# Will this change to a Trainium2 kernel pass its check?

The kernel runs 3 model parts in a row (ast, sdxl, stablelm) on the 8 cores of one Trainium2 chip. It is written with Tile and Bass and kept as a source tree under src/, which a build step joins into one file. The check builds it, runs it in the instruction-level simulator with the race detector on, and compares the outputs with a reference. The source before the change passes.

## The change

~~~diff
--- a/src/common/attend.py
+++ b/src/common/attend.py
@@ -66,6 +66,7 @@
                 self.row(0, 0)
             else:
                 rest.step(name)
+        scores(2)
         self.block(0, 0, 0)
         self.row(0, 1)
         self.block(0, 0, 1)
@@ -78,9 +79,8 @@
         scores(2)
         self.block(0, 2, 0)
         meanwhile()
-        scores(2)
         self.block(0, 2, 1)
-        meanwhile()
+        scores(2)
         self.row(1)
         scores(2)
         for u in range(1, last):
@@ -278,7 +278,7 @@
             ins = nc.tensor.transpose(out[:, tb * P : (tb + 1) * P], mixn.ap[:, tb, :], k.ident[:])
         m = k.pe.tick(ins)
         mixn.give(k.pe)
-        self.place(u, m, out, slice(0, UNIT), self.turn_bank, u >= self.last - 2)
+        self.place(u, m, out, slice(0, UNIT), self.turn_bank, u >= self.last - 1)
         self.after_unit(u)
     def block_turn(self, blocks, bank, done):
         k, nc, u = self.k, self.k.nc, self.last
--- a/src/common/qkv.py
+++ b/src/common/qkv.py
@@ -14,14 +14,16 @@
     p.q_marks = {}
     p.got.pop("v", None)
     banks = [k.arena.banks[i] for i in s.kq_banks]
+    flat_free = [(k.pe, k.pe.at), ex.left("sum")]
     for slots, got in GROUPS:
         if got in hooks:
             hooks[got]()
         if not got:
             own(k, p, s, banks)
-            spread(k, p, slots[0], [(tally, mark) for _, tally, mark in p.h_ready])
+            spread(k, p, slots[0], [*flat_free, *((tally, mark) for _, tally, mark in p.h_ready)])
             continue
-        k.warm(s.warm, k.arena.banks[7])
+        if got != "die_b":
+            k.warm(s.warm, k.arena.banks[5])
         tally, mark = p.got[got]
         tally.wait(T, mark)
         spread(k, p, slots[0], [(tally, mark)])
@@ -59,12 +61,10 @@
             ins = T.matmul(bank.ap[:, :OWN], lhsT=w[:, b * P : (b + 1) * P], rhs=p.hTq[:, 0, c, :], start=n == 0, stop=n == last)
     k.pe.tick(ins)
 def spread(k, p, slot, ready):
-    if slot == 0:
-        ready = [*ready, k.exchange.left("sum")]
     for tally, mark in ready:
-        tally.wait(k.nc.vector, mark)
-    k.dve.tick(k.nc.vector.tensor_copy(p.h_flat[:, :, slot * OWN : (slot + 1) * OWN], p.hTq[:, slot]))
-    p.flat_mark = k.dve.at
+        tally.wait(k.nc.gpsimd, mark)
+    k.pool.tick(k.nc.gpsimd.tensor_copy(p.h_flat[:, :, slot * OWN : (slot + 1) * OWN], p.hTq[:, slot]))
+    p.flat_mark = k.pool.at
 def block(k, p, s, b, slots, bank):
     w = k.stream.use(f"{s.layer}_kq")
     a, z = slots[0], slots[-1] + 1
@@ -114,7 +114,7 @@
         units, bank, w = s.heads.units, k.arena.banks[s.v_banks[n]], k.stream.use(f"{s.layer}_v")
         out, middle = bank.ap[:, : units * HEAD], s.chunks // 2
         if half == 0:
-            k.dve.wait(nc.tensor, p.flat_mark)
+            k.pool.wait(nc.tensor, p.flat_mark)
             bank.claim(nc.tensor)
         for c in range(middle * half, s.chunks if half else middle):
             h = p.h_flat[:, c, n * P : (n + 1) * P]
--- a/src/sdxl/self_attention.py
+++ b/src/sdxl/self_attention.py
@@ -18,8 +18,8 @@
     share(k, p, norm, y0, lambda: k.warm(11, k.arena.banks[1]), buffer=p.hTq)
     p.ones = zero_row(k, p.Q)
     k.warm(1, k.arena.banks[5])
-    k.stream.window(13, k.exchange.left("die_b"))
     kqv(k, p, Split("sdxl", HEADS, CHUNKS, BANKS, START, LATER))
+    k.stream.window(13, k.exchange.left("k"))
 def out(k, p, y0):
     nc, ex = k.nc, k.exchange
     bias, banks = p.wide_of("b_o"), k.arena.banks[0:4]
~~~

## Review

The diff moves the h_flat copies in src/common/qkv.py from the vector engine to gpsimd, changes the sum wait and skips one warm call. Which tallies, tiles and banks do kqv, own, spread and block use?

~~~text
$ cat -n src/common/qkv.py | sed -n '1,80p'
1	from src.common.dims import ACTF, ALU, DIE, HEAD, OWN, P, UNIT
2	from src.common.heads import far_plan
3	GROUPS = (((0,), None), ((1,), "pair_a"), ((2,), "die_a"), ((3,), "die_b"))
4	V_CHUNKS = 3
5	class Split:
6	    def __init__(self, layer, heads, chunks, banks, start, later=(), q_on_act=False, bias=None, warm=0):
7	        self.layer, self.heads, self.chunks, self.bias, self.warm, units = layer, heads, chunks, bias, warm, heads.units
8	        self.kq_banks, self.v_banks, self.half_banks = banks
9	        self.start, self.later, self.q_on_act = start, later, q_on_act
10	        self.contents = [("k", u) for u in range(units)] + [("q", u) for u in range(units)]
11	        self.k_blocks = (units + 1) // 2
12	def kqv(k, p, s, hooks={}):
13	    units, ex, T, pool = s.heads.units, k.exchange, k.nc.tensor, k.nc.gpsimd
14	    p.q_marks = {}
15	    p.got.pop("v", None)
16	    banks = [k.arena.banks[i] for i in s.kq_banks]
17	    for slots, got in GROUPS:
18	        if got in hooks:
19	            hooks[got]()
20	        if not got:
21	            own(k, p, s, banks)
22	            spread(k, p, slots[0], [(tally, mark) for _, tally, mark in p.h_ready])
23	            continue
24	        k.warm(s.warm, k.arena.banks[7])
25	        tally, mark = p.got[got]
26	        tally.wait(T, mark)
27	        spread(k, p, slots[0], [(tally, mark)])
28	        last = slots is GROUPS[-1][0]
29	        if last:
30	            for eng in (k.nc.vector, k.nc.scalar):
31	                for sent in map(ex.sent, ("k0", "k")):
32	                    sent.wait(eng, sent.at)
33	        for b in range(s.k_blocks):
34	            mark = block(k, p, s, b, slots, banks[b])
35	            if not last:
36	                continue
37	            evacuate(k, p, s, b, banks[b], mark)
38	            if b == 0:
39	                if "past" in p.got:
40	                    tally, mark = p.got["past"]
41	                    tally.wait(pool, mark)
42	                send(k, p, "k0", far_plan(slice(0, 1), K=p.K), (k.dve,))
43	    p.k_marks = [(k.dve, k.dve.at), (k.act, k.act.at)]
44	    send(k, p, "k", far_plan(slice(1, units), K=p.K))
45	    p.rest = Rest(k, p, s, banks)
46	def send(k, p, name, plan, tallies=None):
47	    for tally in tallies or (k.dve, k.act):
48	        tally.wait(k.nc.gpsimd, tally.at)
49	    k.exchange.send(name, plan, distances=(DIE,))
50	    p.got[name] = k.exchange.got(name)
51	def own(k, p, s, banks):
52	    T, last = k.nc.tensor, len(p.h_ready) - 1
53	    for n, (c, tally, mark) in enumerate(p.h_ready):
54	        tally.wait(T, mark)
55	        w = k.stream.use_chunk(f"{s.layer}_kq", c)
56	        for b, bank in enumerate(banks):
57	            if n == 0:
58	                bank.claim(T)
59	            ins = T.matmul(bank.ap[:, :OWN], lhsT=w[:, b * P : (b + 1) * P], rhs=p.hTq[:, 0, c, :], start=n == 0, stop=n == last)
60	    k.pe.tick(ins)
61	def spread(k, p, slot, ready):
62	    if slot == 0:
63	        ready = [*ready, k.exchange.left("sum")]
64	    for tally, mark in ready:
65	        tally.wait(k.nc.vector, mark)
66	    k.dve.tick(k.nc.vector.tensor_copy(p.h_flat[:, :, slot * OWN : (slot + 1) * OWN], p.hTq[:, slot]))
67	    p.flat_mark = k.dve.at
68	def block(k, p, s, b, slots, bank):
69	    w = k.stream.use(f"{s.layer}_kq")
70	    a, z = slots[0], slots[-1] + 1
71	    out = bank.ap[:, a * OWN : z * OWN].rearrange("p (s t) -> p s t", t=OWN)
72	    for c in range(s.chunks):
73	        ins = k.nc.tensor.matmul(out, lhsT=w[:, c, b * P : (b + 1) * P], rhs=p.hTq[:, a:z, c, :], start=c == 0, stop=c == s.chunks - 1)
74	    return k.pe.tick(ins)
75	def evacuate(k, p, s, b, bank, mark, engines=None):
76	    nc = k.nc
77	    for side, (eng, tally) in enumerate(engines or ((nc.vector, k.dve), (nc.scalar, k.act))):
78	        name, u = s.contents[2 * b + side]
79	        rows = slice(side * HEAD, (side + 1) * HEAD)
80	        k.pe.wait(eng, mark)
~~~

Lines 61 to 67 show the copy on vector with the sum wait for slot 0, and lines 30 to 32 show later waits on vector and scalar; own, block and send are seen. The value half and Rest are not yet seen. From the same file: who reads h_flat, which banks are claimed, and on which mark?

~~~text
$ cat -n src/common/qkv.py | sed -n '80,159p'
80	        k.pe.wait(eng, mark)
81	        dst = p.K[0:HEAD, 0, u, :] if name == "k" else p.Q[0:HEAD, u * UNIT : (u + 1) * UNIT]
82	        src, bias = bank.ap[rows, :UNIT], s.bias(b)[rows] if s.bias else None
83	        if eng is nc.vector:
84	            tally.tick(nc.vector.tensor_copy(dst, src) if bias is None else nc.vector.tensor_scalar(dst, src, bias, None, ALU.add))
85	        else:
86	            tally.tick(nc.scalar.copy(dst, src) if bias is None else nc.scalar.activation(dst, src, ACTF.Identity, bias=bias))
87	        if name == "q":
88	            p.q_marks[u] = tally, tally.at
89	        bank.give(tally)
90	class Rest:
91	    def __init__(self, k, p, s, banks):
92	        self.k, self.p, self.s = k, p, s
93	        self.blocks = list(zip(range(s.k_blocks, s.heads.units), banks[s.k_blocks :]))
94	        self.halves = [(n, half) for n in range(V_CHUNKS) for half in range(2)]
95	        self.v_left = k.exchange.left("v")
96	        self.on_sent = None
97	    def step(self, name):
98	        if name == "q":
99	            self.queries()
100	        else:
101	            self.values()
102	        if not (self.blocks or self.halves):
103	            self.p.h_pair_read = (self.k.pe, self.k.pe.at)
104	    def queries(self):
105	        k, s = self.k, self.s
106	        b, bank = self.blocks.pop(0)
107	        mark = block(k, self.p, s, b, range(1, DIE), bank)
108	        evacuate(k, self.p, s, b, bank, mark, 2 * ((k.nc.scalar, k.act) if s.q_on_act else (k.nc.vector, k.dve),))
109	        if not self.blocks:
110	            k.stream.release(f"{s.layer}_kq", mark)
111	    def values(self):
112	        k, p, s, nc = self.k, self.p, self.s, self.k.nc
113	        n, half = self.halves.pop(0)
114	        units, bank, w = s.heads.units, k.arena.banks[s.v_banks[n]], k.stream.use(f"{s.layer}_v")
115	        out, middle = bank.ap[:, : units * HEAD], s.chunks // 2
116	        if half == 0:
117	            k.dve.wait(nc.tensor, p.flat_mark)
118	            bank.claim(nc.tensor)
119	        for c in range(middle * half, s.chunks if half else middle):
120	            h = p.h_flat[:, c, n * P : (n + 1) * P]
121	            ins = nc.tensor.matmul(out, lhsT=h, rhs=w[:, c, :], start=c == 0, stop=c == s.chunks - 1)
122	        if half == 0:
123	            return
124	        k.pe.wait(nc.scalar, k.pe.tick(ins))
125	        self.v_left[0].wait(nc.scalar, self.v_left[1])
126	        k.act.tick(nc.scalar.copy(p.V[:, 0, n, 0:units, 0:HEAD], out.rearrange("p (u e) -> p u e", u=units)))
127	        bank.give(k.act)
128	        k.act.wait(nc.gpsimd, k.act.at)
129	        k.exchange.send("v", far_plan(slice(0, units), V=p.V, chunk=n), distances=(DIE,))
130	        if not self.halves:
131	            k.stream.release(f"{s.layer}_v")
132	            p.v_marks = [(k.act, k.act.at)]
133	            p.got["v"] = k.exchange.got("v")
134	            self.on_sent()
~~~

The hunks of the change use h_flat, flat_mark, left, window and warm, and lines 61 to 67 of src/common/qkv.py write h_flat. From these names: where is h_flat placed, who calls kqv, where are window and left defined and used, and where is warm defined?

~~~text
$ grep -rnE 'h_flat|flat_mark|\.left\(|def left|window\(|def warm|[^a-z]kqv\(|Split\(' src
src/sdxl/self_attention.py:21:    k.stream.window(13, k.exchange.left("die_b"))
src/sdxl/self_attention.py:22:    kqv(k, p, Split("sdxl", HEADS, CHUNKS, BANKS, START, LATER))
src/sdxl/self_attention.py:35:    k.stream.window(52, (k.pe, k.pe.at))
src/sdxl/mlp.py:39:    k.stream.window(17, (k.pe, k.pe.at))
src/sdxl/plan.py:36:        self.h_flat = a.shared("h_flat", [P, CHUNKS, UNIT], BF16, tag="sdxl_h_flat")
src/sdxl/cross_attention.py:123:    k.stream.window(52)
src/schedule.py:32:        k.stream.window(9)
src/schedule.py:41:        def warm(n=8):
src/common/arena.py:44:    h_flat=(39680, 7680),
src/common/core.py:23:    def warm(self, n, bank, cols=512):
src/common/stream.py:49:    def window(self, kilobytes, *after):
src/common/mlp.py:65:            k.stream.window(c.windows[got], k.exchange.left(got))
src/common/mlp.py:72:                k.stream.window(c.windows[unit], (k.pe, k.pe.at))
src/common/exchange.py:19:    def left(self, name):
src/common/attend.py:9:        k.stream.window(windows[0], ex.left("v"))
src/common/attend.py:19:            k.stream.window(windows[1], (k.pe, k.pe.at + 8))
src/common/qkv.py:12:def kqv(k, p, s, hooks={}):
src/common/qkv.py:63:        ready = [*ready, k.exchange.left("sum")]
src/common/qkv.py:66:    k.dve.tick(k.nc.vector.tensor_copy(p.h_flat[:, :, slot * OWN : (slot + 1) * OWN], p.hTq[:, slot]))
src/common/qkv.py:67:    p.flat_mark = k.dve.at
src/common/qkv.py:95:        self.v_left = k.exchange.left("v")
src/common/qkv.py:117:            k.dve.wait(nc.tensor, p.flat_mark)
src/common/qkv.py:120:            h = p.h_flat[:, c, n * P : (n + 1) * P]
src/ast/layer.py:29:            tally, mark = k.exchange.left("die_b")
src/ast/mlp.py:65:    k.stream.window((11, 13)[i], (k.dve, k.dve.at), (k.act, k.act.at))
src/ast/plan.py:65:        self.h_flat = a.shared("h_flat", [P, CHUNKS, UNIT], BF16, tag="ast_h_flat")
src/ast/attention.py:13:    kqv(k, p, Split(f"ast{i}", HEADS, CHUNKS, BANKS, START, q_on_act=True, bias=lambda b: cols.by_layer("b_kq", i, b), warm=1), hooks)
src/ast/attention.py:22:    k.stream.window(19, (k.pe, k.pe.at))
src/stablelm/layer.py:56:    k.stream.window(17, k.exchange.left("lm_h"))
~~~

The grep shows h_flat placed by src/common/arena.py line 44 at 39680 with 7680 bytes, and warm in src/common/core.py line 23. From that placement: which other tiles lie on bytes 39680 to 47360?

~~~text
$ cat -n src/common/arena.py | sed -n '1,80p'
1	from src.common.dims import BANK, BF16, F32, P
2	from src.common.tally import Slot
3	RING = 91 * 1024
4	KEPT = RING
5	KEPT_PLAN = dict(
6	    ident=(0, 256),
7	    cols=(256, 1024),
8	    wide=(1280, 9216),
9	    x=(10496, 5120),
10	    memT=(15616, 4096),
11	    b_down=(15616, 2560),
12	    xn=(20736, 2560),
13	    hT=(23296, 1920),
14	    mix_in=(25216, 1920),
15	    stats=(27136, 192),
16	    small=(27328, 64),
17	    nm2=(27392, 64),
18	    nmb=(27456, 64),
19	    recs=(27520, 64),
20	    onehot=(27584, 1024),
21	    nmc=(28608, 64),
22	    nmcT=(28672, 1152),
23	    kvc=(29824, 832),
24	    lm_tables=(30656, 512),
25	    lm_cos=(31168, 384),
26	    lm_sin=(31840, 384),
27	    lm_masks=(32512, 512),
28	    idle=(33024, 1024),
29	    lm_shift=(34048, 32),
30	    token=(34112, 64),
31	)
32	KEPT_BYTES = 34176
33	SHARED = KEPT + KEPT_BYTES
34	SHARED_PLAN = dict(
35	    Q=(0, 3840),
36	    K=(3840, 7680),
37	    V=(11520, 3968),
38	    PT0=(15488, 4608),
39	    PT1=(20096, 4608),
40	    mixT=(24704, 2304),
41	    mixn0=(27008, 384),
42	    mixn1=(27392, 384),
43	    ast_hT=(49920, 4608),
44	    h_flat=(39680, 7680),
45	    sdxl_hTq=(54528, 7680),
46	    scratch=(30336, 2304),
47	    KTc=(33280, 2560),
48	    Vs=(27776, 2560),
49	    Vc=(35840, 3840),
50	    mem=(57600, 4096),
51	    q2=(7680, 3840),
52	    PTc=(39680, 3840),
53	    mix_tok=(27904, 2560),
54	    hT_all=(49920, 7680),
55	    sdxl_part=(21760, 7680),
56	    ast_hid=(39680, 4608),
57	    ast_part=(44288, 1536),
58	    ast_sums=(62208, 1536),
59	    sums_in=(39680, 10240),
60	    hid=(57600, 7680),
61	    act0=(65280, 768),
62	    act1=(66048, 768),
63	    lm_hT=(0, 3840),
64	    lm_xres=(3840, 2048),
65	    lm_K=(5888, 3072),
66	    lm_V=(8960, 2112),
67	    lm_K_far=(11520, 3072),
68	    lm_V_far=(14592, 2112),
69	    lm_Q=(16704, 3072),
70	    lm_wv=(29440, 10240),
71	    lm_cos0=(39680, 384),
72	    lm_cos1=(40064, 384),
73	    lm_sin0=(40448, 384),
74	    lm_sin1=(40832, 384),
75	    lm_PT0=(42752, 1344),
76	    lm_PT1=(44096, 1344),
77	    lm_mixT=(45440, 1536),
78	    lm_y=(46976, 2048),
79	    lm_mix_all=(49920, 6144),
80	    lm_vT=(60672, 1536),
~~~

The diff moves the warm call to banks[5] and the grep shows src/ast/attention.py line 13 as a kqv caller with warm=1. From that line: which banks and hooks does this layer pass to kqv?

~~~text
$ cat -n src/ast/attention.py | sed -n '1,60p'
1	from src.ast.config import BANKS, CHUNKS, EPS, HEADS, NORM_BANKS, PIECES, START
2	from src.ast.plan import GROUP
3	from src.common.consts import zero_row
4	from src.common.mlp import Norm, share
5	from src.common.qkv import GROUPS, Split, kqv
6	from src.common.residual import project, seed
7	def qkv(k, p, i, x, filler, hooks):
8	    cols = p.cols
9	    g, b = (lambda c, key=key: p.early.get(key, i, c) for key in ("g_a", "b_a"))
10	    share(k, p, Norm(EPS, g, b, NORM_BANKS, GROUPS, grouped=GROUP), x, filler, buffer=p.hTq)
11	    p.ones = zero_row(k, p.Q) if i else 0
12	    k.warm(1, k.arena.banks[5])
13	    kqv(k, p, Split(f"ast{i}", HEADS, CHUNKS, BANKS, START, q_on_act=True, bias=lambda b: cols.by_layer("b_kq", i, b), warm=1), hooks)
14	def out(k, p, i, filler, meanwhile=None):
15	    nc = k.nc
16	    k.loaded(f"b_o{i}", nc.vector)
17	    tally, mark = p.x_mark
18	    tally.wait(nc.vector, mark)
19	    bias, banks = p.wide_of("b_o", i), k.arena.banks[4:6]
20	    seeds = [seed(k, bank, n, (0, p.x[:, at : at + n], bias[:, at : at + n])) for (_, _, at, n), bank in zip(PIECES, banks)]
21	    k.stream.ahead = 4
22	    k.stream.window(19, (k.pe, k.pe.at))
23	    filler()
24	    project(k, p, f"ast{i}_o", p.mix_in, PIECES, banks, seeds, HEADS.phases(p.got), meanwhile)
~~~

The arena lines show ast_hid, ast_part, sums_in and PTc overlapping h_flat at 39680 to 47360; src/ast/attention.py imports BANKS and calls zero_row before kqv. Which banks do the configs name, where are these tiles used, and where is zero_row defined?

~~~text
$ grep -rnE 'BANKS *=|def zero_row|sums_in|ast_hid|ast_part|PTc|p\.hid\b|p\.part\b|h_ready|START *=|LATER *=' src
src/sdxl/config.py:8:NORM_BANKS = ((0, 3, False), (3, 5, True), (5, 8, False), (8, 10, True))
src/sdxl/config.py:9:Y0_BANKS = ((0, 2, False), (2, 3, True), (3, 4, False), (4, 6, True))
src/sdxl/config.py:12:BANKS = ((0, 1, 2, 3, 6), (5, 4, 3), (0, 1, 2))
src/sdxl/config.py:13:START, LATER = ("v", "v", "own", "q", "far", "v", "row", "v"), (("v",), ("v",), ("q",))
src/sdxl/mlp.py:57:                lhsT = p.hid[:, m, tb * P : (tb + 1) * P]
src/sdxl/mlp.py:61:            dst, src = p.part[:, tb, at : at + cols], bank.ap[:, :cols]
src/sdxl/mlp.py:79:    moves = [(p.part[q : q + n, chunk, :], p.sums_in[row : row + n, slot, :]) for row, n, chunk, q in runs]
src/sdxl/mlp.py:97:            ins = accumulate(k, bank, cols, [(k.ident[:OWN, :OWN], p.sums_in[:, slot, part] if slot else p.part[:OWN, 0, part])])
src/sdxl/plan.py:51:        self.PTc = a.shared("PTc", [P, 2 * CHUNKS, OWN], BF16)
src/sdxl/plan.py:58:        self.sums_in = a.shared("sums_in", [OWN, 4, WIDTH], BF16)
src/sdxl/cross_attention.py:77:        dst = p.PTc[:, 2 * first + 4 * half : 2 * first + 4 * half + 4, :].rearrange("p h n -> p (h n)")
src/sdxl/cross_attention.py:91:            ins = nc.tensor.matmul(bank.ap[:OWN, j * V_COLS : (j + 1) * V_COLS], lhsT=p.PTc[:, h, :], rhs=p.Vc[:, h, :V_COLS], start=True, stop=True)
src/common/arena.py:52:    PTc=(39680, 3840),
src/common/arena.py:56:    ast_hid=(39680, 4608),
src/common/arena.py:57:    ast_part=(44288, 1536),
src/common/arena.py:59:    sums_in=(39680, 10240),
src/common/mlp.py:22:    p.h_ready = layer_norm(k, x, c.eps, c.banks, c.gain, c.shift, out=out, filler=filler, **c.layer_norm)
src/common/mlp.py:49:    for n, (j, tally, mark) in enumerate(p.h_ready):
src/common/mlp.py:56:                bank.ap[:, :OWN], lhsT=weights(k, c, names[i], m, j), rhs=p.hT_all[:, 0, j, :], start=n == 0, stop=n == len(p.h_ready) - 1
src/common/mlp.py:58:            if n == len(p.h_ready) - 1:
src/common/mlp.py:73:            out = p.hid[:, m, cols]
src/common/consts.py:64:def zero_row(k, Q):
src/common/qkv.py:22:            spread(k, p, slots[0], [(tally, mark) for _, tally, mark in p.h_ready])
src/common/qkv.py:52:    T, last = k.nc.tensor, len(p.h_ready) - 1
src/common/qkv.py:53:    for n, (c, tally, mark) in enumerate(p.h_ready):
src/ast/config.py:9:NORM_BANKS = ((0, 2, False), (2, 3, True), (3, 5, False), (5, 6, True))
src/ast/config.py:12:BANKS = ((0, 1, 2), (4, 5, 6), (0, 1, 3))
src/ast/config.py:13:START = ("v", "v", "q", "own", "v", "v", "v", "far", "v", "row")
src/ast/mlp.py:33:        yield p.hid[:, m, slot * OWN : (slot + 1) * OWN], k.stream.use(f"ast{i}_down{entry}")[:, n, at : at + cols]
src/ast/mlp.py:50:                        out, lhsT=w, rhs=p.hid[:, m, OWN : 2 * OWN], start=(entry, j, n) == (0, 0, 0), stop=m == OWN_BLOCKS - 1, skip_group_check=True
src/ast/mlp.py:57:                dst = p.part[:, CHUNKS // 2 * half : CHUNKS // 2 * (half + 1), :].rearrange("p c n -> p (c n)")
src/ast/mlp.py:64:    ex.send("sum", lambda me, to: [(flat(p.part[:]), flat(p.sums_in[:]))], distances=(1,))
src/ast/mlp.py:81:            ins = nc.tensor.matmul(out, lhsT=p.sums_in[:, c, :], rhs=k.ident[:], start=False, stop=True, skip_group_check=True)
src/ast/plan.py:75:        self.hid = a.shared("ast_hid", [P, OWN_BLOCKS, 2 * OWN], BF16)
src/ast/plan.py:77:        self.part = a.shared("ast_part", [P, CHUNKS, OWN], BF16)
src/ast/plan.py:78:        self.sums_in = a.shared("ast_sums", [P, CHUNKS, OWN], BF16)
src/stablelm/inputs.py:6:BANKS = ((0, 5, False), (5, 10, True))
~~~

The import in src/ast/attention.py line 3 takes zero_row from src/common/consts.py, and Q is handed to it before kqv. Which engine fills that row, and does gpsimd carry that work ahead of the moved copies?

~~~text
$ cat -n src/common/consts.py | sed -n '30,90p'
30	            if isinstance(src, list):
31	                for row, col, s in src:
32	                    n, m = s.shape
33	                    self.k.side(self.name, self.rows[at + row : at + row + n, col : col + m], s, queue)
34	            else:
35	                n = src.shape[-1] // P
36	                self.k.side(self.name, self.rows[at : at + n, :], src.rearrange("(n p) -> n p", p=P), queue)
37	    def turn(self, bank):
38	        k, nc = self.k, self.k.nc
39	        k.loaded(self.name, nc.tensor)
40	        k.pool.wait(nc.tensor, k.ident_mark)
41	        bank.claim(nc.tensor)
42	        out = bank.ap.bitcast(BF16)[:, : self.total]
43	        m = k.pe.tick(nc.tensor.transpose(out, self.rows[: self.total, :], k.ident[: self.total, : self.total]))
44	        k.pe.wait(nc.vector, m)
45	        m = k.dve.tick(nc.vector.tensor_copy(self.cols[:], out))
46	        bank.give(k.dve)
47	        for eng in (nc.vector, nc.scalar):
48	            k.dve.wait(eng, m)
49	    def by_layer(self, key, layer, n):
50	        at = self.first[key] + 2 * n + layer
51	        return self.cols[:, at : at + 1]
52	    def get(self, key, start=0, n=1):
53	        key, layer = key if key not in self.first else (key, 0)
54	        at = self.first[key] + layer * self.layer_cols[key] + start
55	        return self.cols[:, at : at + n]
56	def clear_qk(k, Q, K, V, units):
57	    nc = k.nc
58	    k.dve.tick(nc.vector.memset(V[:, 0, :, units, HEAD:], 1.0))
59	    k.dve.tick(nc.vector.memset(Q[64:P, units.start * UNIT : units.stop * UNIT], 0.0))
60	    k.dve.tick(nc.vector.memset(K[64:P, :, units], 0.0))
61	def ones_row(k, K, units):
62	    k.dve.wait(k.nc.vector, k.dve.at)
63	    k.dve.tick(k.nc.vector.memset(K[64:65, :, units], 1.0))
64	def zero_row(k, Q):
65	    nc = k.nc
66	    k.pe.wait(nc.gpsimd, k.pe.at)
67	    k.pool.wait(nc.gpsimd, k.pool.at)
68	    return k.pool.tick(nc.gpsimd.memset(Q[64:65], 0.0))
~~~

The diff adds scores(2) ahead of block(0, 0, 0), removes a meanwhile call and changes last - 2 to last - 1 in an argument of self.place. From these hunks: what do scores and meanwhile run?

~~~text
$ cat -n src/common/attend.py | sed -n '1,80p'
1	from src.common.dims import ACTF, ALU, AXIS, BF16, DIE, HEAD, P, SCALE, UNIT
2	from src.common.heads import mix_plan
3	from src.common.tally import Slot
4	def attend(k, p, heads, windows, after_v=None, gelu=True, v_bias=None):
5	    ex, nc = k.exchange, k.nc
6	    att = Attention(k, heads, p)
7	    k.stream.ahead = 3
8	    def v_sent():
9	        k.stream.window(windows[0], ex.left("v"))
10	        if after_v:
11	            after_v()
12	    def after_unit(u):
13	        ex.drain("k0", "k", "v")
14	        for tally in (k.act, k.dve):
15	            tally.wait(nc.gpsimd, tally.at)
16	        last = u == heads.units - 1
17	        ex.send(heads.arrival(u), mix_plan(heads, u, p.mixT, p.mix_in), distances=range(DIE))
18	        if u == 0:
19	            k.stream.window(windows[1], (k.pe, k.pe.at + 8))
20	        if last:
21	            n = ex.sent("past").at // 8
22	            ex.send("past", lambda me, to: [(k.ident[:32, 0:1], k.token[:, n : n + 1])], distances=(DIE,))
23	            p.got["past"] = ex.got("past")
24	    ready = [(k.pool, p.ones), *p.k_marks]
25	    for eng in (nc.scalar, nc.vector):
26	        for name in heads.arrivals():
27	            ex.sent(name).wait(eng, ex.sent(name).at)
28	    p.rest.on_sent = v_sent
29	    att.run(ready, p, after_unit, v_bias)
30	    for name in heads.arrivals():
31	        p.got[name] = ex.got(name)
32	    if gelu:
33	        nc.scalar.preload_act_table(ACTF.Gelu_apprx_tanh)
34	class Attention:
35	    def __init__(self, k, heads, p):
36	        self.k, self.h = k, heads
37	        self.Q, self.K, self.V, self.mixT, self.PT, self.mixn = p.Q, p.K, p.V, p.mixT, p.PT, p.mixn
38	        b = k.arena.banks
39	        self.s_banks, self.t_banks, self.a_bank, self.r_bank = b[0:4], b[4:6], b[6], b[7]
40	        self.turn_bank = Slot(self.r_bank.ap[:HEAD])
41	        self.turn_bank.credits = list(self.r_bank.credits)
42	        self.nm2, self.nmb, self.recs = p.maxima
43	        self.maxima, self.rows, self.row_read, self.t_marks, self.norm_marks = {}, {}, {}, {}, {}
44	        self.scored = self.exps = 0
45	    def run(self, ready, p, after_unit, v_bias):
46	        self.p, self.far_k, self.after_unit, self.v_bias = p, (p.got["k0"], p.got["k"]), after_unit, v_bias
47	        self.q_marks, rest = p.q_marks, p.rest
48	        last = self.last = self.h.units - 1
49	        steps = [(u, tb, half) for u in range(1, last + 1) for tb in range(3) for half in range(2)]
50	        later = list(rest.s.later)
51	        def meanwhile():
52	            if later:
53	                for name in later.pop(0):
54	                    rest.step(name)
55	        def scores(n=1):
56	            for step in steps[:n]:
57	                self.score(*step)
58	            del steps[:n]
59	        for name in rest.s.start:
60	            if name in ("own", "far"):
61	                for tally, mark in ready:
62	                    tally.wait(self.k.nc.tensor, mark)
63	                for tb in range(3):
64	                    self.half(tb, int(name == "far"))
65	            elif name == "row":
66	                self.row(0, 0)
67	            else:
68	                rest.step(name)
69	        self.block(0, 0, 0)
70	        self.row(0, 1)
71	        self.block(0, 0, 1)
72	        meanwhile()
73	        scores(2)
74	        self.block(0, 1, 0)
75	        self.row(0, 2)
76	        self.block(0, 1, 1)
77	        meanwhile()
78	        scores(2)
79	        self.block(0, 2, 0)
80	        meanwhile()
~~~

Line 13 of src/sdxl/config.py and lines 45 to 80 show LATER of sdxl holding v, v and q steps that run after the new scores(2), and sdxl value chunk 2 uses banks[3] with s_banks being banks 0 to 3. The zero_row fill is on gpsimd behind pe and pool waits. From run: which bank does score claim?

~~~text
$ cat -n src/common/attend.py | sed -n '80,159p'
80	        meanwhile()
81	        scores(2)
82	        self.block(0, 2, 1)
83	        meanwhile()
84	        self.row(1)
85	        scores(2)
86	        for u in range(1, last):
87	            first = u == 1
88	            self.chunk(u, 0)
89	            scores()
90	            self.before_last(u - 1)
91	            self.chunk(u, 1)
92	            if not first:
93	                self.finish(u - 1)
94	            scores()
95	            self.chunk(u, 2)
96	            if first:
97	                self.block_values(0, 0, self.a_bank)
98	            scores()
99	            self.chunk(u, 3)
100	            if first:
101	                self.block_values(0, 1, self.a_bank)
102	            scores()
103	            self.chunk(u, 4)
104	            if first:
105	                self.finish(0)
106	            scores()
107	            if not first:
108	                self.values(u, 0)
109	                self.values(u, 1)
110	            self.row(u + 1)
111	            self.chunk(u, 5)
112	            if first:
113	                self.values(u, 0)
114	                self.values(u, 1)
115	            self.values(u, 2)
116	            self.turn(u - 1)
117	            self.values(u, 3)
118	            scores()
119	        self.block(last, 0, 0)
120	        self.before_last(last - 1)
121	        self.block(last, 0, 1)
122	        self.finish(last - 1)
123	        self.block(last, 1, 0)
124	        self.block_values(last, 0, self.s_banks[0])
125	        self.block(last, 1, 1)
126	        self.turn(last - 1)
127	        self.block(last, 2, 0)
128	        self.block_values(last, 1, self.s_banks[1])
129	        self.block(last, 2, 1)
130	        self.block_values(last, 2, self.s_banks[2])
131	        self.block_turn((0, 1), self.turn_bank, False)
132	        self.block_turn((2,), self.s_banks[3], True)
133	        self.r_bank.credits += self.turn_bank.credits
134	    def query(self, u, tb):
135	        tally, mark = self.q_marks[u]
136	        tally.wait(self.k.nc.tensor, mark)
137	        return self.Q[:, u * UNIT + tb * P : u * UNIT + (tb + 1) * P]
138	    def half(self, tb, half):
139	        k, nc = self.k, self.k.nc
140	        bank = k.arena.banks[self.p.rest.s.half_banks[tb]]
141	        if half == 1:
142	            self.far_k[0][0].wait(nc.tensor, self.far_k[0][1])
143	        q = self.query(0, tb)
144	        bank.claim(nc.tensor)
145	        k.pe.wait(nc.vector, k.pe.tick(nc.tensor.matmul(bank.ap[:, :UNIT], lhsT=q, rhs=self.K[:, half, 0, :], start=True, stop=True)))
146	        k.dve.tick(nc.vector.tensor_reduce(self.nm2[:, 0, tb, half : half + 1], bank.ap[:, :UNIT], axis=AXIS.X, op=ALU.max, negate=True))
147	        bank.give(k.dve)
148	        if half == 1:
149	            k.dve.wait(nc.vector, k.dve.at)
150	            nm = self.nm2[:, 0, tb]
151	            self.maxima[0, tb] = k.dve.tick(nc.vector.tensor_tensor(self.nmb[:, 0, tb : tb + 1], nm[:, 0:1], nm[:, 1:2], op=ALU.min))
152	    def score(self, u, tb, half):
153	        k, nc = self.k, self.k.nc
154	        self.scored += half == 0
155	        first = 2 * ((self.scored + 1) % 2)
156	        pair, q = self.s_banks[first : first + 2], self.query(u, tb)
157	        pair[half].claim(nc.tensor)
158	        if half == 1:
159	            self.far_k[1][0].wait(nc.tensor, self.far_k[1][1])
~~~

The imports in src/common/arena.py and src/common/attend.py take Slot from src/common/tally.py, and the score pairs and value chunk 2 of sdxl both claim bank 3. How does claim behave when the previous holder has not yet given the bank back?

~~~text
$ cat -n src/common/tally.py | sed -n '1,75p'
1	class Tally:
2	    def __init__(self, tc, name):
3	        self.sem = tc.alloc_semaphore(name)
4	        self.at = 0
5	        self.seen = {}
6	    def tick(self, ins, by=1):
7	        ins.then_inc(self.sem, by)
8	        self.at += by
9	        return self.at
10	    def expect(self, by):
11	        self.at += by
12	        return self.at
13	    def wait(self, eng, mark):
14	        if mark > self.seen.get(eng.engine, 0):
15	            eng.wait_ge(self.sem, mark)
16	            self.seen[eng.engine] = mark
17	class Slot:
18	    def __init__(self, ap):
19	        self.ap = ap
20	        self.credits = []
21	    def claim(self, eng):
22	        for tally, mark in self.credits:
23	            tally.wait(eng, mark)
24	        self.credits = []
25	    def give(self, tally, mark=None):
26	        self.credits.append((tally, tally.at if mark is None else mark))
~~~

Lines 21 to 26 of src/common/tally.py show claim waiting on credits and never on a missing give; lines 154 to 157 put score (1, 1) on banks 2 and 3. In sdxl it now lands between the two halves of value chunk 2 on bank 3. Who reads the score bank, and what does the tensor engine wait for in between?

~~~text
$ cat -n src/common/attend.py | sed -n '159,238p'
159	            self.far_k[1][0].wait(nc.tensor, self.far_k[1][1])
160	        ins = nc.tensor.matmul(pair[half].ap[:, :UNIT], lhsT=q, rhs=self.K[:, half, u, :], start=True, stop=True)
161	        if half == 0:
162	            return
163	        k.pe.wait(nc.vector, k.pe.tick(ins))
164	        if u >= 2:
165	            k.pe.wait(nc.vector, self.row_read[u - 2])
166	        src = k.arena.psum[:, first : first + 2, :UNIT]
167	        self.maxima[u, tb] = k.dve.tick(nc.vector.tensor_reduce(self.nmb[:, u % 2, tb : tb + 1], src, axis=AXIS.XY, op=ALU.max, negate=True))
168	        for bank in pair:
169	            bank.give(k.dve)
170	    def row(self, u, block=None):
171	        k, nc = self.k, self.k.nc
172	        blocks = range(3) if block is None else (block,)
173	        k.dve.wait(nc.tensor, self.maxima[u, blocks[-1]])
174	        self.r_bank.claim(nc.tensor)
175	        out = self.r_bank.ap[HEAD : HEAD + 1]
176	        for tb in blocks:
177	            ins = nc.tensor.matmul(out[:, tb * P : (tb + 1) * P], lhsT=self.nmb[:, u % 2, tb : tb + 1], rhs=k.ident[:], start=True, stop=True)
178	        self.row_read[u] = k.pe.tick(ins)
179	        k.pe.wait(nc.scalar, k.pe.at)
180	        a, z = blocks[0] * P, (blocks[-1] + 1) * P
181	        m = k.act.tick(nc.scalar.copy(self.Q[HEAD : HEAD + 1, u * UNIT + a : u * UNIT + z], out[:, a:z]))
182	        for tb in blocks:
183	            self.rows[u, tb] = m
184	        self.r_bank.give(k.act)
185	    def keys(self, u, c):
186	        half, c = divmod(c, 3)
187	        return self.K[:, half, u, c * P : (c + 1) * P]
188	    def exp_bank(self):
189	        self.exps += 1
190	        bank = self.t_banks[self.exps % 2]
191	        bank.claim(self.k.nc.tensor)
192	        return bank
193	    def exp(self, step, ins, bank, src, dst):
194	        k, nc, u = self.k, self.k.nc, step[0]
195	        k.pe.wait(nc.scalar, k.pe.tick(ins))
196	        self.PT[u % 2].claim(nc.scalar)
197	        self.t_marks[step] = k.act.tick(nc.scalar.activation(dst, src, ACTF.Exp, scale=SCALE))
198	        bank.give(k.act)
199	    def chunk(self, u, c):
200	        k, nc = self.k, self.k.nc
201	        k.act.wait(nc.tensor, self.rows[u, 2])
202	        bank = self.exp_bank()
203	        ins = nc.tensor.matmul(bank.ap[:, :UNIT], lhsT=self.keys(u, c), rhs=self.Q[:, u * UNIT : (u + 1) * UNIT], start=True, stop=True)
204	        self.exp((u, c), ins, bank, bank.ap[:, :UNIT], self.PT[u % 2].ap[:, c, :])
205	    def block(self, u, tb, half):
206	        k, nc = self.k, self.k.nc
207	        k.act.wait(nc.tensor, self.rows[u, tb])
208	        bank, q = self.exp_bank(), self.query(u, tb)
209	        for c in range(3):
210	            ins = nc.tensor.matmul(bank.ap[:, c * P : (c + 1) * P], lhsT=self.keys(u, 3 * half + c), rhs=q, start=True, stop=True)
211	        src = bank.ap[:, :UNIT].rearrange("p (c n) -> p c n", c=3)
212	        self.exp((u, tb, half), ins, bank, src, self.PT[u % 2].ap[:, 3 * half : 3 * half + 3, tb * P : (tb + 1) * P])
213	    def wait_values(self, far):
214	        for tally, mark in self.p.v_marks:
215	            tally.wait(self.k.nc.tensor, mark)
216	        if far:
217	            tally, mark = self.p.got["v"]
218	            tally.wait(self.k.nc.tensor, mark)
219	    def sum(self, u, tb, c, out, start, stop):
220	        lhsT, v = self.PT[u % 2].ap[:, c, tb * P : (tb + 1) * P], self.V[:, c // 3, c % 3, u, : HEAD + 1]
221	        return self.k.nc.tensor.matmul(out, lhsT=lhsT, rhs=v, start=start, stop=stop, skip_group_check=True)
222	    def values(self, u, c):
223	        k, n = self.k, HEAD + 1
224	        if c == 0:
225	            self.a_bank.claim(k.nc.tensor)
226	        k.act.wait(k.nc.tensor, self.t_marks[u, c])
227	        for tb in range(3):
228	            ins = self.sum(u, tb, c, self.a_bank.ap[:, tb * n : (tb + 1) * n], (c, tb) == (0, 0), c == 5)
229	        if c == 5:
230	            self.summed(u, ins)
231	    def block_values(self, u, tb, bank):
232	        k, n = self.k, HEAD + 1
233	        col = tb * n if u == 0 else 0
234	        if u or tb == 0:
235	            bank.claim(k.nc.tensor)
236	        for half in range(2):
237	            self.wait_values(half == 1)
238	            k.act.wait(k.nc.tensor, self.t_marks[u, tb, half])
~~~

Line 167 shows vector reading banks 2 and 3, and between that score and the next value half the tensor engine waits at lines 174, 191 and 207 for act marks. The opened accumulation of value chunk 2 at line 121 lacks the skip_group_check of line 221. Where do the libraries act on that flag?

~~~text
$ grep -rnE 'skip_group_check|pending.?zero|accumulation.?group|group_check|race.?detect' lib/concourse
(library or docs, not printed)
~~~

Where skip_group_check acts stays open. Which result does the check give for sdxl bank 3, where score tb 1 lands inside value chunk 2?

## Verdict

1. The change adds scores(2) before attend.py:69, drops a fourth meanwhile (LATER has three entries), and moves h_flat copies to gpsimd.
2. Before, sdxl ran value chunk 2 half 0 (bank 3, BANKS in sdxl/config.py:12) at attend.py:72, score (1,0) on banks 0 and 1, half 1 at line 77, then score (1,1) on banks 2 and 3, whose claim waited for the give at qkv.py:127.
3. Now score (1,0) runs first, so scores(2) at line 73 is tb 1: banks 2 and 3 by lines 154 to 157. The claim finds no credit for the open accumulation, since tally.py:21-24 waits on recorded gives alone; start=True at line 160 destroys the partial sum.
4. Vector reads bank 3 at line 167. Half 1 writes it with no claim (qkv.py:116-121). Between them tensor executes lines 74 to 76: act waits at 207, 191 and 174, and the dve mark of maxima[0, 2], older than this reduction. Nothing orders the read before the write: a data race. V would also be wrong.
5. h_flat: the slot 0 copy waits for the pe mark, sum and h_ready; the reader waits on pool. Overlaps with sums_in and PTc were not followed to the end; open, likely covered.
6. The warm move to banks[5], the stream window after kqv, the place threshold, and a group check that might stop the run first stay open, weighed below step 4.

Forecast: data race.

## The check

~~~text
tile_stack_ast_sdxl_stablelm.py: 37 modules, 2705 lines
E   concourse.bass_interp.WorkerRaceCondition: Worker process crashed during simulation: 4 (exit code 1), 7 (exit code 1), 8 (exit code 1)
E   Worker 4 raised bass_rust.RaceCondition: Serialization hazard (Pool instruction with Q7 core 0 writing SBUF partitions 64-79 then Pool instruction with Q7 core 4 writing SBUF partitions 64-79): the earlier instruction is Pool instruction #20 and engine Pool is only synchronized with Pool instructions through #19 when the current instruction issues; two Q7 cores both reading, or both writing, the same 16 SBUF partitions at the same time can corrupt data and hang the Pool engine (seen on trn2 hardware). Make the Pool engine wait for the earlier instruction's completion before it issues the current one.
E   Earlier instruction:
E   I-5745 :  PL Memset wait:S[pool_done]>=13 out=[dt.bfloat16@timed_kernel/Q_108_set+122880:[[1920, 1], [1, 1920]]] mode=Const constant=0  update:S[pool_done]++1 layer=timed_kernel
E   Current instruction:
E   I-5775 :  PL TensorCopy wait:S[sent_sum]>=16 out=[dt.bfloat16@timed_kernel/ast_h_flat_107_set:[[2304, 128], [384, 6], [1, 96]]] in=[dt.bfloat16@timed_kernel/ast_hT_106_set:[[2304, 128], [1, 576]]]  update:S[pool_done]++1 layer=timed_kernel
E   (The other workers' errors are in this exception's `raised`, and on stderr.)
1 failed
~~~

## Finding the cause

The check answered with a Pool hazard: the zero_row memset is instruction 20, and the ast_h_flat copy named with it issues when Pool is synchronized through 19. The bank 3 outcome did not show. Which other gpsimd compute instructions and pool waits stand around the moved copies?

~~~text
$ grep -rnE 'gpsimd|k\.pool|"past"' src
src/sdxl/layer.py:20:    tally.wait(k.nc.gpsimd, mark)
src/sdxl/mlp.py:17:        lands_on=("k0", "k", "v", *HEADS.arrivals(), "memory", "past"),
src/sdxl/mlp.py:31:    tally, mark = p.got["past"]
src/sdxl/mlp.py:32:    tally.wait(k.nc.gpsimd, mark)
src/sdxl/mlp.py:72:                    tally.wait(nc.gpsimd, tally.at)
src/sdxl/memory.py:6:        k.pool.wait(nc.gpsimd, k.pool.at)
src/sdxl/memory.py:7:        k.pool.tick(emit())
src/sdxl/memory.py:8:    pool(lambda: nc.gpsimd.memset(p.Vc[:, :, HEAD], 1.0))
src/sdxl/memory.py:9:    pool(lambda: nc.gpsimd.memset(p.nmcT[:], 0.0))
src/sdxl/memory.py:10:    pool(lambda: nc.gpsimd.tensor_copy(p.onehot[:], k.ident[:, 0:4].unsqueeze(2).to_broadcast([P, 4, P])))
src/sdxl/memory.py:13:    k.pe.wait(nc.gpsimd, k.pe.at)
src/sdxl/memory.py:15:        k.pool.wait(nc.gpsimd, k.pool.at)
src/sdxl/memory.py:16:        k.pool.tick(nc.gpsimd.memset(p.q2[rows, :, side, :], 0.0))
src/sdxl/memory.py:67:    k.act.wait(k.nc.gpsimd, p.v_own_mark)
src/sdxl/cross_attention.py:118:    k.pool.wait(nc.tensor, k.pool.at)
src/schedule.py:59:            hand_over(k, q.rows[t], f"lm_y{t}", ranks=(0,), eng=nc.gpsimd if t == 1 else nc.scalar)
src/common/norm.py:14:        k.pool.tick(k.nc.gpsimd.memset(self.small[:, 7:8], -0.5))
src/common/norm.py:29:    k.dve.wait(nc.gpsimd, k.dve.tick(V.tensor_scalar(rs, var, eps, None, ALU.add)))
src/common/norm.py:30:    k.pool.wait(nc.gpsimd, k.pool.at)
src/common/norm.py:31:    k.pool.wait(V, k.pool.tick(nc.gpsimd.tensor_tensor(rs, rs, b.small[:, 7:8], op=ALU.pow)))
src/common/section.py:11:        pool = k.nc.gpsimd
src/common/section.py:15:        for tally in (k.pe, k.act, k.dve, k.pool):
src/common/section.py:20:    eng, arrived = eng or k.nc.gpsimd, k.exchange.arrived(name)
src/common/mlp.py:24:        tally.wait(nc.gpsimd, tally.at)
src/common/consts.py:4:    m = k.pool.tick(nc.gpsimd.memset(ident[:], 1.0))
src/common/consts.py:5:    k.pool.wait(nc.gpsimd, m)
src/common/consts.py:6:    k.pool.tick(
src/common/consts.py:7:        nc.gpsimd.affine_select(
src/common/consts.py:11:    k.ident_mark = k.pool.at
src/common/consts.py:40:        k.pool.wait(nc.tensor, k.ident_mark)
src/common/consts.py:66:    k.pe.wait(nc.gpsimd, k.pe.at)
src/common/consts.py:67:    k.pool.wait(nc.gpsimd, k.pool.at)
src/common/consts.py:68:    return k.pool.tick(nc.gpsimd.memset(Q[64:65], 0.0))
src/common/exchange.py:34:        for arm in self.nc.gpsimd.switch_core_id(n=ARMS):
src/common/exchange.py:51:                self.nc.gpsimd.remote_dma_fused(transfers, local_sem=self.sent(name).sem)
src/common/exchange.py:57:            for arm in self.nc.gpsimd.switch_core_id(n=ARMS):
src/common/exchange.py:59:                    self.nc.gpsimd.sem_inc(self.sent(name).sem, max(counts))
src/common/exchange.py:66:                tally.wait(self.nc.gpsimd, tally.at)
src/common/attend.py:15:            tally.wait(nc.gpsimd, tally.at)
src/common/attend.py:21:            n = ex.sent("past").at // 8
(83 lines in all)
~~~

The printed message names worker 4 and two more crashed workers. Beside the Memset and TensorCopy pair on Pool, do the errors of workers 7 and 8 in check.log name another cause?

~~~text
$ grep -rnE 'RaceCondition|SemaphoreRace|hazard|I-[0-9]+ :' check.log
30:bass_rust.RaceCondition: Serialization hazard (Pool instruction with Q7 core 0 writing SBUF partitions 64-79 then Pool instruction with Q7 core 4 writing SBUF partitions 64-79): the earlier instruction is Pool instruction #20 and engine Pool is only synchronized with Pool instructions through #19 when the current in
32:I-5745 :  PL Memset wait:S[pool_done]>=13 out=[dt.bfloat16@timed_kernel/Q_108_set+122880:[[1920, 1], [1, 1920]]] mode=Const constant=0  update:S[pool_done]++1 layer=timed_kernel
34:I-5775 :  PL TensorCopy wait:S[sent_sum]>=16 out=[dt.bfloat16@timed_kernel/ast_h_flat_107_set:[[2304, 128], [384, 6], [1, 96]]] in=[dt.bfloat16@timed_kernel/ast_hT_106_set:[[2304, 128], [1, 576]]]  update:S[pool_done]++1 layer=timed_kernel
48:bass_rust.RaceCondition: Serialization hazard (Pool instruction with Q7 core 0 writing SBUF partitions 64-79 then Pool instruction with Q7 core 4 writing SBUF partitions 64-79): the earlier instruction is Pool instruction #20 and engine Pool is only synchronized with Pool instructions through #19 when the current in
50:I-5745 :  PL Memset wait:S[pool_done]>=13 out=[dt.bfloat16@timed_kernel/Q_108_set+122880:[[1920, 1], [1, 1920]]] mode=Const constant=0  update:S[pool_done]++1 layer=timed_kernel
52:I-5775 :  PL TensorCopy wait:S[sent_sum]>=16 out=[dt.bfloat16@timed_kernel/ast_h_flat_107_set:[[2304, 128], [384, 6], [1, 96]]] in=[dt.bfloat16@timed_kernel/ast_hT_106_set:[[2304, 128], [1, 576]]]  update:S[pool_done]++1 layer=timed_kernel
66:bass_rust.RaceCondition: Serialization hazard (Pool instruction with Q7 core 0 writing SBUF partitions 64-79 then Pool instruction with Q7 core 4 writing SBUF partitions 64-79): the earlier instruction is Pool instruction #20 and engine Pool is only synchronized with Pool instructions through #19 when the current in
68:I-5745 :  PL Memset wait:S[pool_done]>=13 out=[dt.bfloat16@timed_kernel/Q_108_set+122880:[[1920, 1], [1, 1920]]] mode=Const constant=0  update:S[pool_done]++1 layer=timed_kernel
70:I-5775 :  PL TensorCopy wait:S[sent_sum]>=16 out=[dt.bfloat16@timed_kernel/ast_h_flat_107_set:[[2304, 128], [384, 6], [1, 96]]] in=[dt.bfloat16@timed_kernel/ast_hT_106_set:[[2304, 128], [1, 576]]]  update:S[pool_done]++1 layer=timed_kernel
84:E   concourse.bass_interp.WorkerRaceCondition: Worker process crashed during simulation: 4 (exit code 1), 7 (exit code 1), 8 (exit code 1)
85:E   Worker 4 raised bass_rust.RaceCondition: Serialization hazard (Pool instruction with Q7 core 0 writing SBUF partitions 64-79 then Pool instruction with Q7 core 4 writing SBUF partitions 64-79): the earlier instruction is Pool instruction #20 and engine Pool is only synchronized with Pool instructions through #19
87:E   I-5745 :  PL Memset wait:S[pool_done]>=13 out=[dt.bfloat16@timed_kernel/Q_108_set+122880:[[1920, 1], [1, 1920]]] mode=Const constant=0  update:S[pool_done]++1 layer=timed_kernel
[cut]
~~~

Check.log shows the same Memset and TensorCopy pair three times. The grep shows norm.py:30, consts.py:67 and memory.py:6 each waiting for the pool tally before Pool work, while the moved copy has no such wait. Does a pool wait in spread remove the hazard?

The message names a serialization hazard on Pool: the Memset of Q[64:65] (instruction 20) and then the TensorCopy into ast_h_flat, with Pool synchronized only through instruction 19. The Memset comes from zero_row, src/common/consts.py:68, called at src/ast/attention.py:11. The copy is the one that the change moved from vector to gpsimd in spread of src/common/qkv.py. Spread waits for the pe mark, the sum mark and the h_ready marks, but for no mark of Pool itself, so nothing makes the Memset complete before the copy issues, and both write SBUF partitions 64 to 79. Pool work in zero_row (consts.py:67) and in norm.py:30 waits for k.pool.at first; the moved copy does not. The later copies of slots 1 to 3 wait for no Pool mark either.

~~~diff
--- a/src/common/qkv.py
+++ b/src/common/qkv.py
@@ -63,6 +63,7 @@
 def spread(k, p, slot, ready):
     for tally, mark in ready:
         tally.wait(k.nc.gpsimd, mark)
+    k.pool.wait(k.nc.gpsimd, k.pool.at)
     k.pool.tick(k.nc.gpsimd.tensor_copy(p.h_flat[:, :, slot * OWN : (slot + 1) * OWN], p.hTq[:, slot]))
     p.flat_mark = k.pool.at
 def block(k, p, s, b, slots, bank):
~~~

The Pool serialization hazard likely disappears for every slot, since each copy then waits for the Pool instruction before it. The check likely still fails later, in sdxl self attention, with a data race or a group error on bank 3, where score (1, 1) lands between the halves of value chunk 2.

~~~text
tile_stack_ast_sdxl_stablelm.py: 37 modules, 2706 lines
E   concourse.bass_interp.WorkerFailure: Worker process crashed during simulation: 2 (exit code 1), 4 (exit code 1), 5 (exit code 1), 6 (exit code 1), 8 (exit code 1)
E   Worker 2 raised RuntimeError: I-12355: start=True matmul into psum clears the has_written bits of its PSUM bank on partitions 0-127 while an accumulation group is still open there (no stop=True yet): that group's next start=False matmul would overwrite its partial sums instead of accumulating
E   caused by RuntimeError: in instruction I-12355: OpDebugInfo(OpDebugInfoData { op_name: None, tensorizer_id: None, filename: Some("tile_stack_ast_sdxl_stablelm.py"), lineno: Some(1460), bass_funcname: Some("common_attend__Attention.score"), kernel_name: Some("test_tile_stack_ast_sdxl_stablelm:timed_kernel"), 
E   (The other workers' errors are in this exception's `raised`, and on stderr.)
1 failed
~~~

The pool wait cured the Pool hazard, and the message now names Attention.score starting a group in a bank whose accumulation is open, as lines 154 to 160 and value chunk 2 predict. How do finish, turn and place use the banks once five scores pairs come before the unit loop?

~~~text
$ cat -n src/common/attend.py | sed -n '236,312p'
236	        for half in range(2):
237	            self.wait_values(half == 1)
238	            k.act.wait(k.nc.tensor, self.t_marks[u, tb, half])
239	            for c in range(3 * half, 3 * half + 3):
240	                ins = self.sum(u, tb, c, bank.ap[:, col : col + n], c == 0, c == 5)
241	        if u == 0 and tb == 2:
242	            self.summed(u, ins)
243	        elif u:
244	            m = k.pe.tick(ins)
245	            if tb == 2:
246	                self.PT[u % 2].give(k.pe)
247	            self.divide(u, m, bank, slice(tb, tb + 1))
248	    def summed(self, u, ins):
249	        m = self.k.pe.tick(ins)
250	        self.PT[u % 2].give(self.k.pe)
251	        self.divide(u, m, self.a_bank, slice(0, 3))
252	    def before_last(self, u):
253	        if u:
254	            self.values(u, 4)
255	    def finish(self, u):
256	        if u:
257	            self.values(u, 5)
258	        else:
259	            self.block_values(0, 2, self.a_bank)
260	    def divide(self, u, mark, bank, blocks):
261	        k, nc, count = self.k, self.k.nc, blocks.stop - blocks.start
262	        k.pe.wait(nc.vector, mark)
263	        sums = bank.ap[:, : count * (HEAD + 1)].rearrange("t (b n) -> t b n", b=count)
264	        rec = self.recs[:, u % 2, blocks]
265	        k.dve.wait(nc.vector, k.dve.tick(nc.vector.reciprocal(rec, sums[:, :, HEAD])))
266	        mixn = self.mixn[u % 2]
267	        mixn.claim(nc.vector)
268	        wide = rec.unsqueeze(2).to_broadcast([P, count, HEAD])
269	        k.dve.tick(nc.vector.tensor_tensor(mixn.ap[:, blocks], sums[:, :, :HEAD], wide, op=ALU.mult))
270	        bank.give(k.dve)
271	        self.norm_marks[u] = k.dve.at
272	    def turn(self, u):
273	        k, nc = self.k, self.k.nc
274	        k.dve.wait(nc.tensor, self.norm_marks[u])
275	        self.turn_bank.claim(nc.tensor)
276	        out, mixn = self.turn_bank.ap.bitcast(BF16), self.mixn[u % 2]
277	        for tb in range(3):
278	            ins = nc.tensor.transpose(out[:, tb * P : (tb + 1) * P], mixn.ap[:, tb, :], k.ident[:])
279	        m = k.pe.tick(ins)
280	        mixn.give(k.pe)
281	        self.place(u, m, out, slice(0, UNIT), self.turn_bank, u >= self.last - 1)
282	        self.after_unit(u)
283	    def block_turn(self, blocks, bank, done):
284	        k, nc, u = self.k, self.k.nc, self.last
285	        k.dve.wait(nc.tensor, self.norm_marks[u])
286	        bank.claim(nc.tensor)
287	        out, mixn = bank.ap.bitcast(BF16)[:HEAD], self.mixn[u % 2]
288	        for tb in blocks:
289	            ins = nc.tensor.transpose(out[:, tb * P : (tb + 1) * P], mixn.ap[:, tb, :], k.ident[:])
290	        m = k.pe.tick(ins)
291	        self.place(u, m, out, slice(blocks[0] * P, (blocks[-1] + 1) * P), bank, done)
292	        if done:
293	            mixn.give(k.pe)
294	            self.after_unit(u)
295	    def place(self, u, mark, src, span, bank, on_dve):
296	        k, nc = self.k, self.k.nc
297	        at, src = self.h.mix_col(u), src[:, span]
298	        dst = self.mixT[self.h.mix_rows(u), at + span.start : at + span.stop]
299	        bias = self.v_bias(u) if self.v_bias else None
300	        eng, tally = (nc.vector, k.dve) if on_dve else (nc.scalar, k.act)
301	        k.pe.wait(eng, mark)
302	        if on_dve:
303	            tally.tick(nc.vector.tensor_copy(dst, src) if bias is None else nc.vector.tensor_scalar(dst, src, bias, None, ALU.add))
304	        else:
305	            tally.tick(nc.scalar.copy(dst, src) if bias is None else nc.scalar.activation(dst, src, ACTF.Identity, bias=bias))
306	        bank.give(tally)
~~~

The change also moves the sdxl window after kqv, and v_sent at line 9 of src/common/attend.py opens a window when the last value half is done. Does window depend on the order of releases and use calls?

~~~text
$ cat -n src/common/stream.py | sed -n '1,80p'
1	from src.common.arena import RING
2	from src.common.dims import P
3	from src.common.tally import Tally
4	STEP = 3200
5	AHEAD = 5
6	class Entry:
7	    def __init__(self, name, chunks, *sources):
8	        self.name, self.chunks, self.sources, cols = name, chunks, [], 0
9	        for src in sources:
10	            self.sources.append((cols, src.shape[-1], src))
11	            cols += src.shape[-1]
12	        self.cols = cols
13	        self.bytes = 2 * chunks * cols
14	        self.offset = self.ap = None
15	        self.steps = []
16	        self.marks = []
17	        self.freed = None
18	class Side:
19	    def __init__(self, name, emit, size):
20	        self.name, self.emit, self.bytes = name, emit, size
21	class Stream:
22	    def __init__(self, k):
23	        self.k, self.nc, self.eng = k, k.nc, k.nc.sync
24	        self.sems = [Tally(k.tc, f"load{i}") for i in range(2 * AHEAD)]
25	        self.queue, self.resident, self.by_name, self.late = [], [], {}, []
26	        self.head = 0
27	        self.steps = []
28	        self.ahead = 3
29	    def add(self, items):
30	        self.queue += items
31	        for e in items:
32	            assert e.name not in self.by_name, e.name
33	            self.by_name[e.name] = e
34	    def use(self, name, eng=None):
35	        e = self.by_name[name]
36	        while e.ap is None:
37	            self.late.append(self.queue[0].name)
38	            assert self._next(), f"{name}: the ring is too small for this order"
39	        for tally, mark in e.marks:
40	            tally.wait(eng or self.nc.tensor, mark)
41	        return e.ap
42	    def use_chunk(self, name, c):
43	        e = self.by_name[name]
44	        end, tally, mark = next(s for s in e.steps if s[0] > c)
45	        tally.wait(self.nc.tensor, mark)
46	        return e.ap[:, c, :]
47	    def release(self, name, mark=None):
48	        self.by_name[name].freed = self.k.pe.at if mark is None else mark
49	    def window(self, kilobytes, *after):
50	        left = 1024 * kilobytes
51	        while self.queue and self.queue[0].bytes <= left:
52	            size = self.queue[0].bytes
53	            for tally, mark in after:
54	                tally.wait(self.eng, mark)
55	            if not self._next():
56	                return
57	            left -= size
58	    def _next(self):
59	        e = self.queue[0]
60	        if isinstance(e, Side):
61	            self.queue.pop(0)
62	            e.emit()
63	            return True
64	        at = self.head if self.head + e.bytes <= RING else 0
65	        over = [r for r in self.resident if r.offset < at + e.bytes and r.offset + r.bytes > at]
66	        if any(r.freed is None for r in over):
67	            return False
68	        self.queue.pop(0)
69	        for r in over:
70	            self.k.pe.wait(self.eng, r.freed)
71	        self.resident = [r for r in self.resident if r not in over] + [e]
72	        e.offset = at
73	        flat = self.k.arena.ring[:, at // 2 : at // 2 + e.bytes // 2]
74	        e.ap = flat.rearrange("p (c m) -> p c m", c=e.chunks)
75	        step = min([max(1, STEP // (2 * e.cols)), *(src.group for _, _, src in e.sources if isinstance(src, Grouped))])
76	        for c in range(0, e.chunks, step):
77	            part = slice(c, min(c + step, e.chunks))
78	            self._step([(e.ap[p, c, at : at + n], ap) for at, n, src in e.sources for p, c, ap in parts(src, part)])
79	            e.steps.append((part.stop, *self.steps[-1]))
80	        e.marks = self.steps[-AHEAD:]
~~~

The grep put LATER and BANKS on lines 12 and 13 of src/sdxl/config.py, with value chunk 2 split over the first two entries. What text stands round those lines, for a patch that finishes the chunk before the next score pair?

~~~text
$ cat -n src/sdxl/config.py | sed -n '1,40p'
1	from src.common.heads import Heads
2	WIDTH = 1280
3	CHUNKS = 10
4	OWN_BLOCKS = 10
5	MEM = 128
6	MEM_CHUNKS = 16
7	OWN_KV = 160
8	NORM_BANKS = ((0, 3, False), (3, 5, True), (5, 8, False), (8, 10, True))
9	Y0_BANKS = ((0, 2, False), (2, 3, True), (3, 4, False), (4, 6, True))
10	EPS = 1e-5
11	HEADS = Heads(5)
12	BANKS = ((0, 1, 2, 3, 6), (5, 4, 3), (0, 1, 2))
13	START, LATER = ("v", "v", "own", "q", "far", "v", "row", "v"), (("v",), ("v",), ("q",))
14	PIECES = tuple((str(i // 2), 320 * (i % 2), 320 * i, 320) for i in range(4))
~~~

In src/common/stream.py, window takes queued entries within its byte budget and stops at a resident entry in the way that is not released, and line 12 of src/sdxl/config.py fixes bank 3 for value chunk 2. The diff also moves warm to banks[5]. Where do the tree's other lines use banks, and does a hook inside kqv take bank 5?

~~~text
$ grep -rnE 'banks\[|\.warm\(|hooks|\.later|LATER' src
src/sdxl/self_attention.py:5:from src.sdxl.config import BANKS, CHUNKS, EPS, HEADS, LATER, PIECES, START, Y0_BANKS
src/sdxl/self_attention.py:18:    share(k, p, norm, y0, lambda: k.warm(11, k.arena.banks[1]), buffer=p.hTq)
src/sdxl/self_attention.py:20:    k.warm(1, k.arena.banks[5])
src/sdxl/self_attention.py:21:    kqv(k, p, Split("sdxl", HEADS, CHUNKS, BANKS, START, LATER))
src/sdxl/self_attention.py:25:    bias, banks = p.wide_of("b_o"), k.arena.banks[0:4]
src/sdxl/config.py:13:START, LATER = ("v", "v", "own", "q", "far", "v", "row", "v"), (("v",), ("v",), ("q",))
src/sdxl/mlp.py:34:    share(k, p, norm, p.x, lambda: k.warm(9, k.arena.banks[5]))
src/sdxl/mlp.py:40:    marks = partial(k, p, rest, lambda n: seeds(k, p, c, PIECES[n : n + 1], k.arena.banks[n : n + 1]))
src/sdxl/mlp.py:52:            bank = banks[n % 6]
src/sdxl/mlp.py:84:    banks = k.arena.banks[0:4]
src/sdxl/memory.py:21:        bank = banks[6 + h]
src/sdxl/memory.py:39:    nc, bank = k.nc, k.arena.banks[0]
src/sdxl/memory.py:55:    nc, bank = k.nc, k.arena.banks[1]
src/sdxl/cross_attention.py:11:    ready = layer_norm(k, p.x, EPS, NORM_BANKS, g, b, filler=lambda: k.warm(9, k.arena.banks[5]))
src/sdxl/cross_attention.py:12:    k.warm(1, k.arena.banks[5])
src/sdxl/cross_attention.py:14:    for half, bank in enumerate(k.arena.banks[0:2]):
src/sdxl/cross_attention.py:36:    bank = k.arena.banks[(0, 6)[n % 2]]
src/sdxl/cross_attention.py:51:    nc, bank = k.nc, k.arena.banks[7]
src/sdxl/cross_attention.py:69:        bank = k.arena.banks[2 + half]
src/sdxl/cross_attention.py:85:    banks = k.arena.banks[4 : 4 + n]
src/sdxl/cross_attention.py:102:    nc, bank = k.nc, k.arena.banks[6]
src/sdxl/cross_attention.py:125:    warm = lambda n: k.warm(n, k.arena.banks[1])
src/sdxl/cross_attention.py:142:    bias, banks = p.wide_of("b_co"), k.arena.banks[0:4]
src/sdxl/cross_attention.py:143:    start = lambda n: seed(k, banks[n], PIECES[n][3], (0, *(t[:, PIECES[n][2] : PIECES[n][2] + PIECES[n][3]] for t in (p.x, bias))))
src/schedule.py:42:            k.warm(n, k.arena.banks[2])
src/schedule.py:47:        stages = [lambda: s.cols.turn(k.arena.banks[6]), *lm_plan.constants(k, q, *k.arena.banks[6:8])]
src/common/norm.py:55:    banks = [k.arena.banks[i] for i in (6, 7, 4, 3)]
src/common/mlp.py:46:    k.warm(1, banks[5])
src/common/mlp.py:52:            bank = banks[len(names) * m + i]
src/common/mlp.py:75:                bank = banks[(len(names) * unit + i) % 6]
src/common/attend.py:50:        later = list(rest.s.later)
src/common/attend.py:124:        self.block_values(last, 0, self.s_banks[0])
src/common/attend.py:128:        self.block_values(last, 1, self.s_banks[1])
src/common/attend.py:130:        self.block_values(last, 2, self.s_banks[2])
src/common/attend.py:132:        self.block_turn((2,), self.s_banks[3], True)
src/common/attend.py:140:        bank = k.arena.banks[self.p.rest.s.half_banks[tb]]
src/common/attend.py:156:        pair, q = self.s_banks[first : first + 2], self.query(u, tb)
src/common/attend.py:190:        bank = self.t_banks[self.exps % 2]
src/common/qkv.py:9:        self.start, self.later, self.q_on_act = start, later, q_on_act
src/common/qkv.py:12:def kqv(k, p, s, hooks={}):
(76 lines in all)
~~~

That grep is for the bank users; the definition of warm stands at line 23 of src/common/core.py. Does warm claim its bank or wait for the readers of the bank it writes?

~~~text
$ cat -n src/common/core.py | sed -n '15,40p'
15	        self.ident = self.arena.kept("ident", [P, P], BF16)
16	        self.idle = self.arena.kept("idle", [P, 512], BF16)
17	        self.token = self.arena.kept("token", [32, 4], BF16)
18	        self.stream = Stream(self)
19	        self.exchange = Exchange(self)
20	    def start_warm(self):
21	        self.dve.tick(self.nc.vector.memset(self.idle[:], 0.0))
22	        self.idle_mark = self.dve.at
23	    def warm(self, n, bank, cols=512):
24	        nc = self.nc
25	        if not n:
26	            return
27	        self.dve.wait(nc.tensor, self.idle_mark)
28	        bank.claim(nc.tensor)
29	        for _ in range(n):
30	            nc.tensor.matmul(bank.ap[:, :cols], lhsT=self.idle[:, :P], rhs=self.idle[:, :cols], start=True, stop=True)
31	    def side(self, name, out, in_, queue=None):
32	        if name not in self.loads:
33	            self.loads[name] = Tally(self.tc, f"load_{name}")
34	        self.loads[name].tick((queue or self.nc.sync).dma_start(out=out, in_=in_), 16)
35	    def loaded(self, name, *engines):
36	        tally = self.loads[name]
37	        for eng in engines:
38	            tally.wait(eng, tally.at)
39	        return tally, tally.at
~~~

The ast layer passes hooks into kqv, and src/ast/layer.py line 29 showed left("die_b") there. Do these hooks write or read a bank between the groups where warm now writes banks[5]?

~~~text
$ cat -n src/ast/layer.py | sed -n '1,60p'
1	from src.ast.attention import out, qkv
2	from src.ast.config import HEADS, LAYERS, OWN_BLOCKS, WIDTH
3	from src.ast.mlp import mlp
4	from src.common.attend import attend
5	from src.common.consts import clear_qk, ones_row
6	from src.common.dims import HEAD, OWN
7	from src.common.norm import measure
8	from src.sdxl import memory
9	def run(k, p, warm, more_loads, stages, sdxl):
10	    nc = k.nc
11	    clear_qk(k, p.Q, p.K, p.V, slice(0, HEADS.units))
12	    loaded = k.loaded("x", nc.vector)
13	    for a in (0, 384):
14	        measure(k, p.x_in[:, a : a + 384], *loaded)
15	    k.warm(8, k.arena.banks[5])
16	    def first_steps():
17	        ones_row(k, p.K, slice(0, HEADS.units))
18	        p.x_mark = k.dve, k.dve.tick(nc.vector.tensor_copy(p.x[:, :WIDTH], p.x_in[:]))
19	    def clear_rest():
20	        rest = slice(HEADS.units, 5)
21	        clear_qk(k, p.Q, p.K, p.V, rest)
22	        ones_row(k, p.K, rest)
23	    for i in range(LAYERS):
24	        x = p.x_in if i == 0 else p.x
25	        if i == 0:
26	            qkv(k, p, i, x, lambda: (warm(5), p.early.turn(k.arena.banks[0])), dict(pair_a=first_steps, die_a=lambda: p.cols.turn(k.arena.banks[7])))
27	        else:
28	            qkv(k, p, i, x, warm, dict(pair_a=lambda: memory.turn(k, sdxl)))
29	            tally, mark = k.exchange.left("die_b")
30	            tally.wait(nc.sync, mark)
31	            more_loads()
32	        v_bias = lambda u, i=i: p.cols.by_layer("b_v", i, u)[:HEAD]
33	        attend(k, p, HEADS, windows=(22, 0), v_bias=v_bias)
34	        if i == 0:
35	            out(k, p, i, lambda: k.warm(4, k.arena.banks[3]), lambda: k.warm(2, k.arena.banks[3]))
36	        else:
37	            out(k, p, i, lambda: memory.make(k, sdxl, stages[:3]))
38	        if i == 1:
39	            sdxl.load_wide(k, ("b_o",))
40	        if i == 0:
41	            mlp(k, p, i, False, warm, clear_rest)
42	        else:
43	            mlp(k, p, i, True, warm, between={OWN_BLOCKS - 1: lambda: [stage() for stage in stages[3:]]})
44	def gather(k, p, y0_all):
45	    tally, mark = p.x_mark
46	    tally.wait(k.nc.gpsimd, mark)
47	    k.exchange.send("y0", lambda me, to: [(p.y0[:, :], y0_all[me * OWN : (me + 1) * OWN, :])] if to == 0 else [])
48	    k.exchange.got("y0")
~~~

Core.py:28 shows warm claiming its bank first. The hooks include pair_a first_steps, die_a with p.cols.turn on banks[7] and pair_a memory.turn; no ast/layer.py hook line passes banks[5]. The open cause is bank 3: does finishing value chunk 2 at the first meanwhile let the early score pairs stand?

The message names a start=True matmul in Attention.score into a bank whose accumulation group is open. The group is value chunk 2 of sdxl: BANKS in src/sdxl/config.py:12 puts it on bank 3, and LATER in line 13 runs its first half at the first meanwhile of run and its second half at the second. The change put scores(2) before block(0, 0, 0) in src/common/attend.py, so that pair takes banks 0 and 1 (lines 154 to 157). The next pair, score (1, 1), takes banks 2 and 3 between the two meanwhiles. Its claim of bank 3 does not wait for the open chunk, since that bank is given at src/common/qkv.py:127 only after the second half. Before the change score (1, 0) stood there, on banks 0 and 1.

~~~diff
--- a/src/sdxl/config.py
+++ b/src/sdxl/config.py
@@ -10,6 +10,6 @@
 EPS = 1e-5
 HEADS = Heads(5)
 BANKS = ((0, 1, 2, 3, 6), (5, 4, 3), (0, 1, 2))
-START, LATER = ("v", "v", "own", "q", "far", "v", "row", "v"), (("v",), ("v",), ("q",))
+START, LATER = ("v", "v", "own", "q", "far", "v", "row", "v"), (("v", "v"), (), ("q",))
 PIECES = tuple((str(i // 2), 320 * (i % 2), 320 * i, 320) for i in range(4))
 
~~~

Score (1, 1) will claim bank 3 after the value copy on scalar has given it, so the group error should disappear. The early scores, the Pool copies and the place threshold stay. The check likely passes; a remaining risk is the order of the stream windows, which now open a step earlier.

~~~text
tile_stack_ast_sdxl_stablelm.py: 37 modules, 2706 lines
Relative error of output 0 in the simulator: 3.935e-03
Relative error of output 1 in the simulator: 4.765e-03
Relative error of output 2 in the simulator: 5.059e-03
1 passed
~~~

The fix was run again with one part left out at a time (lines of the changed kernel):
- src/common/qkv.py:66: needed; without it: E   concourse.bass_interp.WorkerRaceCondition: Worker process crashed during simulation: 4 (exit code 1), 5 (exit code 1), 6 (exit code 1), 7 (exit code 1)
- src/sdxl/config.py:13: needed; without it: E   concourse.bass_interp.WorkerFailure: Worker process crashed during simulation: 2 (exit code 1), 4 (exit code 1), 5 (exit code 1), 6 (exit code 1), 7 (exit code 1), 8 (exit code 1)

## Why

The change moved the h_flat copy in spread, src/common/qkv.py, from vector to gpsimd. Its waits named no Pool mark, so the copy could issue before the zero_row Memset of Q (consts.py:68) had completed; the first run raised a RaceCondition for this pair. With the pool wait added, the next run met a second fault: score (1, 1) took bank 3 between the halves of sdxl value chunk 2. Running both halves at the first meanwhile passed; leaving out either edit failed.

Step 4 of the verdict placed the data race on bank 3, which raised an open-group RuntimeError instead; the race was the Pool pair.

In these runs, the copy on Pool held once it waited for earlier Pool work, and value chunk 2 held where no score took bank 3 between its halves.

Read before the verdict: src/common/qkv.py:1-80, src/common/qkv.py:80-159, src/common/arena.py:1-80, src/ast/attention.py:1-60, src/common/consts.py:30-90, src/common/attend.py:1-80, src/common/attend.py:80-159, src/common/tally.py:1-75, src/common/attend.py:159-238.
